# Will this change to a Trainium2 kernel pass its check?

The kernel runs 3 model parts in a row (pe, gru, lumina) on the 8 cores of one Trainium2 chip. It is written with Tile and Bass and kept as a source tree under src/, which a build step joins into one file. The check builds it, runs it in the instruction-level simulator with the race detector on, and compares the outputs with a reference. The source before the change passes.

## The change

~~~diff
--- a/src/common/banks.py
+++ b/src/common/banks.py
@@ -10,7 +10,6 @@
     ("max_first", (1, 2, 3, 4), "att", "att", ("max",)),
     ("score", (3, 4, 5), "att", "att", ("max_first",)),
     ("out", (6, 7), "att", "att", ()),
-    ("mod", (5, 7), "att", "att", ("score", "out")),
     ("own", (1, 2), "att", "att", ("max", "max_first")),
     ("wo0", (0,), "att", "att", ("max",)),
     ("norm0", (1, 2), "att", "att", ("max", "max_first", "own")),
--- a/src/lumina/mod.py
+++ b/src/lumina/mod.py
@@ -1,8 +1,7 @@
-from src.common import banks, vectors
+from src.common import vectors
 from src.common.names import ACT, P
 from src.lumina.config import GAIN_A, GAIN_M, KC, SHIFT_A, SHIFT_M
-BANKS = banks.of("mod")
-THIRD = 384
+AT = 400
 def vector(k, which, c=0, count=1):
     at = KC * which + c
     return k.sb.l_mod[:, :, :].rearrange("p r j -> p (r j)")[:, at : at + count]
@@ -15,30 +14,21 @@
     k.pool.chain(nc.gpsimd.tensor_mul(sb.l_c0[:, :], sb.l_th[:, :], cond))
     k.pool.chain(nc.gpsimd.tensor_add(sb.l_c0[:, :], sb.l_c0[:, :], cond))
     return k.pool.mark(nc.gpsimd.tensor_scalar_mul(sb.l_silu[:, :], sb.l_c0[:, :], 0.5))
-def rows(k, silu, marks, half):
-    nc, sb, n, part = k.nc, k.sb, THIRD, len(marks)
+def columns(k, silu, blocks, bank):
+    nc, sb = k.nc, k.sb
     k.pe.after(k.pool, silu)
-    if part >= 2:
-        k.pe.after(k.act, marks[part - 2])
     for i in range(3):
         k.stream.wait(k.pe, f"l_mod{i}")
-    ps = sb.bank(BANKS[part % 2])[:, 0:n]
-    for c in range(KC // 2 * half, KC // 2 * (half + 1)):
-        j, lhs = c % 4, sb.l_silu[:, c : c + 1].broadcast_to([P, 32])
-        rhs = sb.l_w_mod[:, c, part * n : (part + 1) * n]
-        inst = nc.tensor.matmul(ps[32 * j : 32 * j + 32], lhsT=lhs, rhs=rhs, start=c < 4, stop=c >= KC - 4, skip_group_check=True)
-    if half:
-        k.act.after(k.pe, k.pe.mark(inst))
-        marks.append(k.act.mark(nc.scalar.copy(sb.l_mrow[:, part * n : (part + 1) * n], ps)))
-def columns(k, mark):
-    nc, sb = k.nc, k.sb
-    k.pe.after(k.act, mark)
-    for j in range(9):
-        inst = nc.tensor.matmul(sb.bank(BANKS[1])[:, j : j + 1], lhsT=sb.l_mrow[:, j * P : (j + 1) * P], rhs=sb.k_32th[:, :], start=True, stop=True)
+    for j in blocks:
+        for c in range(KC):
+            out, w = sb.bank(bank)[:, AT + j : AT + j + 1], sb.l_w_mod[:, c, j * P : (j + 1) * P]
+            inst = nc.tensor.matmul(out, lhsT=w, rhs=sb.l_silu[:, c : c + 1], start=(c == 0), stop=(c == KC - 1), skip_group_check=True)
     return k.pe.mark(inst)
-def keep(k, mark):
+def keep(k, blocks, bank, mark):
+    cols, n = slice(blocks.start, blocks.stop), len(blocks)
     k.dve.after(k.pe, mark)
-    return k.dve.mark(k.nc.vector.tensor_add(k.sb.l_modown[:, :], k.sb.bank(BANKS[1])[:, 0:9], vectors.col(k, "lumina_b_mod", 0, 9)))
+    ps = k.sb.bank(bank)[:, AT + blocks.start : AT + blocks.stop]
+    return k.dve.mark(k.nc.vector.tensor_add(k.sb.l_modown[:, cols], ps, vectors.col(k, "lumina_b_mod", blocks.start, n)))
 def send(k, read, past):
     for line, m in (*past, (k.dve, read)):
         k.pool.after(line, m)
--- a/src/lumina/plan.py
+++ b/src/lumina/plan.py
@@ -11,7 +11,6 @@
     ("l_w_up", W0 + 59904, (P, 12, 512), BF, "gru", "l_ff"),
     ("l_w_down", W0 + 72192, (P, 4, 1536), BF, "gru", "l_down"),
     ("l_silu", 3264, (P, 12), BF, "start", "wo"),
-    ("l_mrow", A0 + 52736, (P, 1152), BF, "att", "att"),
     ("l_modown", 3296, (P, 9), F32, "start", "gru"),
     ("l_mod", 3360, (P, 8, 9), F32, "start", "end"),
     ("l_g1", 3648, (P, 12), F32, "start", "end"),
--- a/src/pe/attention.py
+++ b/src/pe/attention.py
@@ -58,14 +58,17 @@
 def outputs(k, job):
     tiles = CHUNKS[job[0]][3] // P
     return k.sb.bank(BANKS_OUT[job[1]])[:, 0 : tiles * EACH].rearrange("p (t e) -> p t e", e=EACH)
+def hold(k, s, job):
+    j, h = job
+    k.pe.after(k.dve, s.divided.get((j - 1, h)))
+    for pair in s.kept.get(j - 1, ()) if h == 1 else ():
+        k.pe.after(*pair)
 def value(k, s, job, t, tiles):
     sb, (j, h) = k.sb, job
     n = CHUNKS[j][3]
     probs, out = (sb.pe_PT0, sb.pe_PT1)[h], outputs(k, job)
     if t == 0:
-        k.pe.after(k.dve, s.divided.get((j - 1, h)))
-        for pair in s.kept.get(j - 1, ()) if h == 1 else ():
-            k.pe.after(*pair)
+        hold(k, s, job)
     for u in range(t, t + tiles):
         inst = softmax.weigh_unit(k, out, sb.pe_va[:, u, h, 0:EACH], probs[:, u, 0:n], s.scored[job, t], u == 0, u == TILES - 1)
     s.weighed[j, h, t + tiles - 1] = k.pe.mark(inst)
@@ -106,7 +109,7 @@
     k.pe.after(k.pool, p.blank)
     k.pe.after(k.act, n.copied[TILES - 1])
     return State(k)
-def run(k, p, s, after_maxes, read):
+def run(k, p, s, after_maxes, ahead, behind):
     for i in (1, 2):
         p.turns[i, 1].hold(k.pe)
     for which in range(2):
@@ -120,12 +123,15 @@
         maxes.pop(0)()
         call()
     k.pe.after(*s.wide_first.read[s.wide_first.count - 1])
-    k.pe.after(k.dve, read[0])
     beside = len(maxes)
     for i in range(len(units) + 2 + TURN):
         for call in later[i]:
             call()
         if i < len(units):
+            job = units[i][0]
+            if i and job not in (units[i - 1][0], JOBS[-1]):
+                hold(k, s, job)
+                ahead(JOBS.index(job), BANKS_OUT[job[1]])
             score(k, s, *units[i])
         if i in p.late:
             p.late[i]()
@@ -140,6 +146,8 @@
             k.pe.after(k.dve, p.values[2])
             value(k, s, job, t, tiles)
             if t + tiles == TILES:
+                if job not in (JOBS[0], JOBS[-1]):
+                    later[i + DIVIDE].append(lambda job=job: behind(JOBS.index(job), BANKS_OUT[job[1]], s.weighed[*job, TILES - 1]))
                 later[i + DIVIDE].append(lambda job=job: divide(k, s, job))
                 if job[1] == 1:
                     later[i + TURN] += [lambda j=job[0]: turn(k, s, j), lambda j=job[0]: keep(k, s, j)]
--- a/src/pe/first.py
+++ b/src/pe/first.py
@@ -1,8 +1,9 @@
 from src.common import banks, rope, vectors
+from src.common.warm import warm
 from src.lumina import mod
 from src.pe import attention, norm, project
 from src.pe.config import CHUNKS, TILES, by_block
-IDLE = {0: 6, 1: 4}
+IDLE = {0: 6, 1: 4, 2: 3, 3: 3}
 def blank(k, i):
     sb, j, h = k.sb, i // 2 % 2, i % 2
     cols = slice(640 * j, 640 * j + 640)
@@ -80,6 +81,8 @@
     f.gain()
     f.turn(3)
     f.bias()
+    f.value_bias()
+    warm(k, project.BANK_SPARE, 3)
     f.stats(4)
     f.columns()
     f.stats(5)
@@ -91,7 +94,6 @@
     f.product(0, 1)
     f.turn(4)
     f.product(0, 0)
-    f.value_bias()
     f.scale(5)
     f.turn(5)
     f.table(0)
--- a/src/pe/layer.py
+++ b/src/pe/layer.py
@@ -41,7 +41,7 @@
         k.pool.after(k.dve, projected.turns[2, 0].raw)
         k.sp.after(k.pool, k.pool.mark(nc.gpsimd.memset(sb.pe_xo[:, 1], 0.0)))
         load.own_rows(k, loads.own)
-        k.stream.each(down, 3, 2, [(k.pe, k.mod)])
+        k.stream.each(down[2:], 3, 2)
     projected.late[2] = load_behind_projections
     def after_maxes():
         own.append(output.Own(k, loads.own, s.wide.read[s.wide.count - 1]))
@@ -49,16 +49,15 @@
         own.append(t)
         products = [lambda m=m: t.products(range(m, m + 2), free) for m in range(0, 8, 2)]
         return [*own[0].calls(), *products, lambda: t.residual(own[0].mark)]
-    def columns():
-        k.mod = mod.columns(k, rows[-1])
-        read.append(mod.keep(k, k.mod))
-    rows, product = [], projected.beside[6]
-    for i in range(6):
-        projected.beside[i] = lambda i=i: mod.rows(k, projected.silu, rows, i % 2)
-    projected.beside[6] = lambda: (product(), columns())
-    attention.run(k, projected, s, after_maxes, read)
-    (own, first_tokens), read = own, read[0]
+    blocks = lambda n: range(2 * n - 2, 9 if n == 4 else 2 * n)
+    def columns(n, bank):
+        k.mod = mod.columns(k, projected.silu, blocks(n), bank)
+    def keep(n, bank, mark):
+        read.append(mod.keep(k, blocks(n), bank, mark))
+    attention.run(k, projected, s, after_maxes, columns, keep)
+    (own, first_tokens), read = own, read[-1]
     k.x.off(k.sp, "mix2")
+    k.stream.each(down[:2], 2, 2, [(k.pe, k.mod)])
     k.stream.each(down_last, 2, 8)
     h2, parts = output.run(k, s, own.mark, first_tokens, lambda i, ready: mlp.first_part(k, i, ready), lambda mark, cols: mlp.move_residual(k, mark, cols))
     mod.send(k, read, [h2])
~~~

## Review

No result precedes this one. The diff rewrites the run loop of src/pe/attention.py, where the new calls ahead, behind and hold are placed. What do the functions around the hunks at lines 58 to 150 do with the output banks and their marks?

~~~text
$ cat -n src/pe/attention.py | sed -n '1,80p'
1	from collections import defaultdict
2	from src.common import banks, softmax, tables
3	from src.common.names import AXIS, P
4	from src.pe.config import CHUNKS, SCALE, TILES
5	PIECES = ((0, 512), (512, 768))
6	BANKS_NARROW, BANKS_WIDE, BANKS_FIRST = banks.of("max")[:1], banks.of("max")[1:2], banks.of("max_first")[::2]
7	BANKS_SCORE, BANKS_OUT, BANKS_EARLY = banks.of("score"), banks.of("out"), banks.of("tile")
8	JOBS = [(j, h) for j in range(len(CHUNKS)) for h in range(2)]
9	LAST = len(CHUNKS) - 1
10	EACH = 65
11	WAIT, SPARE = 2, 11
12	EARLY = 2
13	DIVIDE, TURN = 1, 2
14	class State:
15	    def __init__(self, k):
16	        self.narrow, self.wide, self.wide_first = (softmax.Pass(slots) for slots in (BANKS_NARROW, BANKS_WIDE, BANKS_FIRST))
17	        self.score_ring, self.early_ring = softmax.Pass(BANKS_SCORE), softmax.Pass(BANKS_EARLY)
18	        self.rows, self.scored, self.weighed, self.divided, self.turned, self.kept = {}, {}, {}, {}, {}, {}
19	        self.first, self.maxes, row = [], [], None
20	        for i, job in enumerate(JOBS):
21	            first, second, finish = max_units(k, self, job, i < EARLY)
22	            self.first += first if i < EARLY else []
23	            units = second if i < EARLY else [unit for pair in zip(first, second) for unit in pair]
24	            self.maxes += [*units[:2], *([row] if row else []), *units[2:]]
25	            row = finish
26	        self.maxes += [lambda: None, row]
27	    def early(self, k, count):
28	        for _ in range(count):
29	            self.first.pop(0)()
30	def max_units(k, s, job, early):
31	    sb, nc = k.sb, k.nc
32	    j, h = job
33	    _, _, t0, n, _, _ = CHUNKS[j]
34	    tiles = n // P
35	    m, marks = sb.pe_m1[:, h, 0:tiles], []
36	    def unit(t, i):
37	        k0, width = PIECES[i]
38	        ring = ((s.early_ring if early else s.narrow), (s.wide if s.score_ring.count else s.wide_first))[i]
39	        softmax.max_unit(k, ring, sb.pe_qa[:, h, t0 + t * P : t0 + (t + 1) * P], sb.pe_ka[:, h], k0, width, sb.pe_m2[:, h, t, i : i + 1])
40	        if (t, i) == (tiles - 1, 1):
41	            k.dve.after(*ring.read[ring.count - 1])
42	            marks.append(k.dve.mark(nc.vector.reduce_max(out=m, in_=sb.pe_m2[:, h, 0:tiles], axis=AXIS.X)))
43	    def finish():
44	        s.rows[job] = k.act, softmax.max_rows(k, m, marks[0], tiles, s.narrow, sb.pe_qa[64:65, h, t0 : t0 + n], k.act)
45	    return [lambda t=t: unit(t, 0) for t in range(tiles)], [lambda t=t: unit(t, 1) for t in range(tiles)], finish
46	def units_of(job):
47	    tiles = 512 // CHUNKS[job[0]][3]
48	    return [(job, t, tiles) for t in range(0, TILES, tiles)]
49	def score(k, s, job, t, tiles):
50	    sb, (j, h) = k.sb, job
51	    _, _, t0, n, _, _ = CHUNKS[j]
52	    probs = (sb.pe_PT0, sb.pe_PT1)[h]
53	    if t == 0:
54	        k.pe.after(*s.rows[job])
55	    free = (k.pe, s.weighed.get((j - 1, h, t + tiles - 1)))
56	    keys = [sb.pe_ka[:, h, u * P : (u + 1) * P] for u in range(t, t + tiles)]
57	    s.scored[job, t] = softmax.score_unit(k, s.score_ring, sb.pe_qa[:, h, t0 : t0 + n], keys, n, SCALE, probs[:, t : t + tiles, 0:n], free)
58	def outputs(k, job):
59	    tiles = CHUNKS[job[0]][3] // P
60	    return k.sb.bank(BANKS_OUT[job[1]])[:, 0 : tiles * EACH].rearrange("p (t e) -> p t e", e=EACH)
61	def value(k, s, job, t, tiles):
62	    sb, (j, h) = k.sb, job
63	    n = CHUNKS[j][3]
64	    probs, out = (sb.pe_PT0, sb.pe_PT1)[h], outputs(k, job)
65	    if t == 0:
66	        k.pe.after(k.dve, s.divided.get((j - 1, h)))
67	        for pair in s.kept.get(j - 1, ()) if h == 1 else ():
68	            k.pe.after(*pair)
69	    for u in range(t, t + tiles):
70	        inst = softmax.weigh_unit(k, out, sb.pe_va[:, u, h, 0:EACH], probs[:, u, 0:n], s.scored[job, t], u == 0, u == TILES - 1)
71	    s.weighed[j, h, t + tiles - 1] = k.pe.mark(inst)
72	def divide(k, s, job):
73	    sb, (j, h) = k.sb, job
74	    out = outputs(k, job)
75	    tiles = out.shape[1]
76	    rec = sb.pe_rl[:, h, 0:tiles]
77	    k.dve.after(k.pe, s.weighed[j, h, TILES - 1])
78	    k.dve.after(k.pe, s.turned.get(j - 1))
79	    k.dve.chain(k.nc.vector.reciprocal(rec, out[:, :, 64]))
80	    wide = rec.unsqueeze(2).broadcast_to([P, tiles, 64])
~~~

Those lines show outputs using columns 0 to tiles times 65 of BANKS_OUT[h], and value waiting at t == 0 on divided and, for h == 1, on s.kept. Going on from divide: which bank and columns do turn and keep use, and in which order does the old run issue score, value, divide and turn?

~~~text
$ cat -n src/pe/attention.py | sed -n '80,159p'
80	    wide = rec.unsqueeze(2).broadcast_to([P, tiles, 64])
81	    s.divided[job] = k.dve.mark(k.nc.vector.tensor_mul(sb.pe_mixt[:, 0:tiles, 64 * h : 64 * h + 64], out[:, :, 0:64], wide))
82	def turn(k, s, j):
83	    sb, tiles = k.sb, CHUNKS[j][3] // P
84	    k.pe.after(k.dve, s.divided[j, 1])
85	    for t in range(tiles):
86	        inst = k.nc.tensor.transpose(turned(k, j, t), sb.pe_mixt[:, t], sb.k_ident[:, :])
87	    s.turned[j] = k.pe.mark(inst)
88	def turned(k, j, t):
89	    bank, at = (BANKS_OUT[1 - t], 0) if j == LAST else (BANKS_OUT[1], t)
90	    return k.sb.bank_bf(bank)[:, at * P : (at + 1) * P]
91	def keep(k, s, j):
92	    sb, nc, (_, _, _, n, each, own) = k.sb, k.nc, CHUNKS[j]
93	    s.kept[j] = []
94	    parts = ((0, 1, k.act, nc.scalar.copy), (1, 1, k.dve, nc.vector.tensor_copy)) if j == LAST else ((0, n // P, k.dve, nc.vector.tensor_copy),)
95	    for t, tiles, line, copy in parts:
96	        owners = P // each
97	        src = k.sb.bank_bf(BANKS_OUT[1 - t])[:, 0 : tiles * P].rearrange("p (c w) -> p c w", w=each)
98	        line.after(k.pe, s.turned[j])
99	        s.kept[j].append((line, line.mark(copy(sb.pe_mix[:, owners * t : owners * (t + tiles), own : own + each], src))))
100	    for pair in s.kept[j]:
101	        k.pool.after(*pair)
102	    k.x.scatter(f"mix{j}", sb.pe_mixall[:, :, own : own + each], sb.pe_mix[:, :, own : own + each], apart=j == LAST)
103	def begin(k, p, n):
104	    for which in range(2):
105	        p.turns[0, which].hold(k.pe)
106	    k.pe.after(k.pool, p.blank)
107	    k.pe.after(k.act, n.copied[TILES - 1])
108	    return State(k)
109	def run(k, p, s, after_maxes, read):
110	    for i in (1, 2):
111	        p.turns[i, 1].hold(k.pe)
112	    for which in range(2):
113	        k.pe.after(k.act, p.raw[2, which])
114	    k.pe.after(*s.early_ring.read[s.early_ring.count - 1])
115	    tables.use(k, tables.ATTENTION)
116	    maxes = s.maxes
117	    units = [unit for job in JOBS for unit in units_of(job)]
118	    later, last = defaultdict(list), []
119	    for call in p.beside:
120	        maxes.pop(0)()
121	        call()
122	    k.pe.after(*s.wide_first.read[s.wide_first.count - 1])
123	    k.pe.after(k.dve, read[0])
124	    beside = len(maxes)
125	    for i in range(len(units) + 2 + TURN):
126	        for call in later[i]:
127	            call()
128	        if i < len(units):
129	            score(k, s, *units[i])
130	        if i in p.late:
131	            p.late[i]()
132	        while maxes and len(maxes) > beside - (i + 1 - WAIT) * beside / (len(units) - SPARE - WAIT):
133	            maxes.pop(0)()
134	            if not maxes:
135	                last = after_maxes()
136	        if last:
137	            last.pop(0)()
138	        if 2 <= i < len(units) + 2:
139	            job, t, tiles = units[i - 2]
140	            k.pe.after(k.dve, p.values[2])
141	            value(k, s, job, t, tiles)
142	            if t + tiles == TILES:
143	                later[i + DIVIDE].append(lambda job=job: divide(k, s, job))
144	                if job[1] == 1:
145	                    later[i + TURN] += [lambda j=job[0]: turn(k, s, j), lambda j=job[0]: keep(k, s, j)]
146	    for call in last:
147	        call()
148	    return s
~~~

Lines 82 to 102 show turn writing bf16 columns of BANKS_OUT[1] (both out banks only for LAST) and keep copying them out; the old loop calls divide one and turn two iterations after the last value. From the diff's hunk in src/pe/layer.py: what are down and down_last, and which waits stand before and after run?

~~~text
$ cat -n src/pe/layer.py | sed -n '1,80p'
1	from src.common import consts, tables, vectors
2	from src.common.lines import Batch
3	from src.gru import layer as gru_layer
4	from src.lumina import layer as lumina_layer
5	from src.lumina import load as lumina_load
6	from src.lumina import mod
7	from src.pe import attention, first, load, mlp, output
8	from src.pe.config import TILES
9	class Loads:
10	    def __init__(self, k):
11	        tc = k.tc
12	        self.early, self.late, self.consts, self.qkv = (Batch(tc, n) for n in ("early", "late", "consts", "qkv"))
13	        self.angles, self.own = (Batch(tc, "angles"), Batch(tc, "angles_rest")), Batch(tc, "own")
14	        self.x = [Batch(tc, f"x{t}") for t in range(TILES)]
15	def start(k):
16	    loads = Loads(k)
17	    first, rest = loads.angles
18	    behind = {4: lambda: vectors.load_early(k, loads.early), 5: lambda: load.angles(k, first, slice(0, 4))}
19	    load.x_and_weights(k, loads.x, loads.qkv, behind)
20	    consts.load(k, loads.consts)
21	    tables.use(k, tables.GATES)
22	    load.angles(k, rest, slice(4, TILES))
23	    k.pid = k.nc.partition_id()
24	    for key, out, in_ in lumina_load.mod_weights(k):
25	        k.stream.push(key, out, in_)
26	    vectors.load_late(k, loads.late)
27	    return loads
28	def run(k):
29	    nc, sb = k.nc, k.sb
30	    loads = start(k)
31	    loads.x[TILES - 1].done(k.sp)
32	    down, down_last = load.down_weights(k)
33	    for key, out, in_ in (*load.output_weights(k), *load.up_weights(k)):
34	        k.stream.push(key, out, in_)
35	    projected, s = first.run(k, loads)
36	    own, read = [], []
37	    def load_behind_projections():
38	        k.sp.after(k.pe, projected.last)
39	        k.sp.after(k.pe, projected.turns[2, 0].turned)
40	        k.sp.after(k.dve, projected.turns[2, 0].raw)
41	        k.pool.after(k.dve, projected.turns[2, 0].raw)
42	        k.sp.after(k.pool, k.pool.mark(nc.gpsimd.memset(sb.pe_xo[:, 1], 0.0)))
43	        load.own_rows(k, loads.own)
44	        k.stream.each(down, 3, 2, [(k.pe, k.mod)])
45	    projected.late[2] = load_behind_projections
46	    def after_maxes():
47	        own.append(output.Own(k, loads.own, s.wide.read[s.wide.count - 1]))
48	        t, free = output.Tokens(k, 0, k.dve), [s.narrow.read[s.narrow.count - 1]]
49	        own.append(t)
50	        products = [lambda m=m: t.products(range(m, m + 2), free) for m in range(0, 8, 2)]
51	        return [*own[0].calls(), *products, lambda: t.residual(own[0].mark)]
52	    def columns():
53	        k.mod = mod.columns(k, rows[-1])
54	        read.append(mod.keep(k, k.mod))
55	    rows, product = [], projected.beside[6]
56	    for i in range(6):
57	        projected.beside[i] = lambda i=i: mod.rows(k, projected.silu, rows, i % 2)
58	    projected.beside[6] = lambda: (product(), columns())
59	    attention.run(k, projected, s, after_maxes, read)
60	    (own, first_tokens), read = own, read[0]
61	    k.x.off(k.sp, "mix2")
62	    k.stream.each(down_last, 2, 8)
63	    h2, parts = output.run(k, s, own.mark, first_tokens, lambda i, ready: mlp.first_part(k, i, ready), lambda mark, cols: mlp.move_residual(k, mark, cols))
64	    mod.send(k, read, [h2])
65	    act = mlp.up(k, h2, parts)
66	    tables.use(k, tables.GATES)
67	    for line in (k.act, k.dve):
68	        k.x.departed(line, k.x.so_far())
69	        k.x.off(line, "mix2")
70	    gru_layer.prefetch(k, lumina_load.projection_weights(k))
71	    lumina_layer.prefetch_early(k)
72	    k.gains = mod.gains(k)
73	    entry = gru_layer.Entry(k, gru_layer.small_loads(k, [(k.pe, k.up_done[0])]))
74	    angles = lumina_layer.Angles(k)
75	    y = mlp.down(k, act, entry.chunk)
76	    return y, entry, angles
~~~

The diff names l_w_mod, l_silu, the stream keys l_mod{i} and the constants that fix unit counts. Where in src/ are these tensors placed, loaded, written and waited for, and what are CHUNKS and TILES?

~~~text
$ grep -rnE 'l_w_mod|l_silu|l_mod[0-9{]|l_mrow|k_32th|^CHUNKS|^TILES|l_w_down|l_modown|k\.mod\b|BANK_SPARE' src
src/pe/first.py:15:        self.angles, self.fold, self.marks, self.tables = rope.Tables(k.sb.pe_angx, project.BANK_SPARE), project.Fold(), {}, {}
src/pe/first.py:28:        norm.turn(self.k, self.n, t, banks.of("tile"), project.BANK_SPARE, IDLE.get(t, 0))
src/pe/first.py:59:        k.cols = vectors.turn(k, self.loads.late, project.BANK_SPARE)
src/pe/first.py:152:        f.summed(2, 0, bank=project.BANK_SPARE)
src/pe/config.py:4:TILES = TOKENS // P
src/pe/config.py:8:CHUNKS = ((0, 4, 0, 512, 64, 0), (4, 4, 512, 512, 64, 64), (8, 2, 1024, 256, 32, 128))
src/pe/layer.py:44:        k.stream.each(down, 3, 2, [(k.pe, k.mod)])
src/pe/layer.py:53:        k.mod = mod.columns(k, rows[-1])
src/pe/layer.py:54:        read.append(mod.keep(k, k.mod))
src/pe/project.py:4:BANK_Q, BANK_K, BANKS_TURN, BANK_V, BANK_SPARE = (banks.of(n) for n in ("q", "k", "pair", "v", "spare"))
src/common/consts.py:9:    ("k_32th", 3968, (P, 1), BF, "start", "end"),
src/common/consts.py:27:    nc.gpsimd.memset(sb.k_32th[:, :], 1 / 32)
src/lumina/config.py:5:TILES = TOKENS // P
src/lumina/output.py:6:BANKS, BANKS_SUM, BANKS_NORM, BANK_SPARE = (banks.of(n) for n in ("part", "sum", "l_norm", "warm_wo2"))
src/lumina/output.py:48:    warm(k, BANK_SPARE, 3)
src/lumina/mlp.py:54:        w, out = sb.l_w_down[:, j, m * P : (m + 1) * P], sb.bank(BANKS_DOWN[m % 4])[:, 0:TOKENS]
src/lumina/plan.py:9:    ("l_w_mod", W_DN, (P, 12, 1152), BF, "start", "qkv"),
src/lumina/plan.py:12:    ("l_w_down", W0 + 72192, (P, 4, 1536), BF, "gru", "l_down"),
src/lumina/plan.py:13:    ("l_silu", 3264, (P, 12), BF, "start", "wo"),
src/lumina/plan.py:14:    ("l_mrow", A0 + 52736, (P, 1152), BF, "att", "att"),
src/lumina/plan.py:15:    ("l_modown", 3296, (P, 9), F32, "start", "gru"),
src/lumina/plan.py:77:    "k_mats", "l_mod", "l_recv", "l_x2", "l_h2all", "l_rsall", "l_u", "l_bgu", "l_w_gate", "l_w_up", "l_w_down", "l_sg", "l_hid", "l_send", "l_y", "l_yn",
src/lumina/mod.py:17:    return k.pool.mark(nc.gpsimd.tensor_scalar_mul(sb.l_silu[:, :], sb.l_c0[:, :], 0.5))
src/lumina/mod.py:24:        k.stream.wait(k.pe, f"l_mod{i}")
src/lumina/mod.py:27:        j, lhs = c % 4, sb.l_silu[:, c : c + 1].broadcast_to([P, 32])
src/lumina/mod.py:28:        rhs = sb.l_w_mod[:, c, part * n : (part + 1) * n]
src/lumina/mod.py:32:        marks.append(k.act.mark(nc.scalar.copy(sb.l_mrow[:, part * n : (part + 1) * n], ps)))
src/lumina/mod.py:37:        inst = nc.tensor.matmul(sb.bank(BANKS[1])[:, j : j + 1], lhsT=sb.l_mrow[:, j * P : (j + 1) * P], rhs=sb.k_32th[:, :], start=True, stop=True)
src/lumina/mod.py:41:    return k.dve.mark(k.nc.vector.tensor_add(k.sb.l_modown[:, :], k.sb.bank(BANKS[1])[:, 0:9], vectors.col(k, "lumina_b_mod", 0, 9)))
src/lumina/mod.py:45:    k.x.gather("mod", k.sb.l_mod[:, :, :], k.sb.l_modown[:, :])
src/lumina/fold.py:49:        rows, by = sb.l_brow[:, at : at + n], sb.k_32th[:, :].broadcast_to([P, out.shape[1] if turned else P])
src/lumina/load.py:12:    return [(f"l_mod{i}", k.sb.l_w_mod[:, 4 * i : 4 * i + 4], src[:, 4 * i : 4 * i + 4]) for i in range(3)]
src/lumina/load.py:19:    out.append(("l_down", [(sb.l_w_down[:, c, at : at + 512], src[:, c, at : at + 512]) for c in range(src.shape[1]) for at in range(0, 1536, 512)]))
~~~

src/pe/config.py line 8 shows chunks of 512, 512 and 256 columns; src/lumina/plan.py line 9 puts l_w_mod at W_DN with life start to qkv, and src/pe/layer.py line 44 gates the down loads on k.mod. The diff drops the mod entry of the bank table: who else holds the banks, and where does the W_DN region reach?

~~~text
$ grep -rnE '^    \("[a-z_0-9]+", \(|W_DN|W0 =|A0 =|^    \("pe_w|^TOKENS|def down_weights' src
src/pe/config.py:2:TOKENS, WIDTH, HIDDEN = 1280, 1024, 4096
src/pe/plan.py:3:W_QKV, W_O, W_UP, W_DN, A0 = 4096, 10240, 26624, 92160, 157696
src/pe/plan.py:4:X_TILES = W_DN + 45056
src/pe/plan.py:8:    ("w_qkvg", W_DN + 27648, (P, 3, 8, P), BF, "start", "qkv"),
src/pe/plan.py:11:    ("w_dn_last", W_DN, (P, 32, 2 * P), BF, "att", "l_wo"),
src/pe/plan.py:12:    ("w_dn", W_DN + 16384, (P, 32, DN_COLS), BF, "att", "down"),
src/pe/plan.py:15:    ("pe_hn", W_DN + 33792, (P, 4, 1024), BF, "start", "qkv"),
src/pe/plan.py:18:    ("pe_t2", W_DN + 41984, (P, 2, 512), BF, "start", "qkv"),
src/pe/load.py:27:def down_weights(k):
src/gru/plan.py:2:from src.pe.plan import A0, W_DN
src/gru/plan.py:3:W0 = 4096
src/gru/plan.py:23:    ("g_y1", W_DN + 16384, (P, 2, 768), BF, "gru", "l_wo"),
src/common/banks.py:3:    ("tile", (0, 1), "start", "qkv", ()),
src/common/banks.py:4:    ("q", (2,), "start", "qkv", ()),
src/common/banks.py:5:    ("k", (3,), "start", "qkv", ()),
src/common/banks.py:6:    ("pair", (4, 5), "start", "qkv", ()),
src/common/banks.py:7:    ("v", (6,), "start", "qkv", ()),
src/common/banks.py:8:    ("spare", (7,), "start", "qkv", ()),
src/common/banks.py:9:    ("max", (0, 1, 2), "att", "att", ()),
src/common/banks.py:10:    ("max_first", (1, 2, 3, 4), "att", "att", ("max",)),
src/common/banks.py:11:    ("score", (3, 4, 5), "att", "att", ("max_first",)),
src/common/banks.py:12:    ("out", (6, 7), "att", "att", ()),
src/common/banks.py:13:    ("mod", (5, 7), "att", "att", ("score", "out")),
src/common/banks.py:14:    ("own", (1, 2), "att", "att", ("max", "max_first")),
src/common/banks.py:15:    ("wo0", (0,), "att", "att", ("max",)),
src/common/banks.py:16:    ("norm0", (1, 2), "att", "att", ("max", "max_first", "own")),
src/common/banks.py:17:    ("wo1", (0,), "wo", "wo", ()),
src/common/banks.py:18:    ("norm1", (1, 2), "wo", "wo", ()),
src/common/banks.py:19:    ("up0", (3, 4, 0, 1), "wo", "up", ("wo1", "norm1")),
src/common/banks.py:20:    ("wo2", (5,), "wo", "wo", ()),
src/common/banks.py:21:    ("norm2", (6, 7), "wo", "wo", ()),
src/common/banks.py:22:    ("up", (2, 5, 6, 7), "up", "up", ()),
src/common/banks.py:23:    ("down", (0, 1, 2, 3), "down", "down", ()),
src/common/banks.py:24:    ("rows0", (4, 7), "gru_out", "gru_out", ()),
src/common/banks.py:25:    ("gate_rx", (0, 1), "gru", "gru", ()),
src/common/banks.py:26:    ("gate_z", (2, 3), "gru", "gru", ()),
src/common/banks.py:27:    ("gate_h", (4,), "gru", "gru", ()),
src/common/banks.py:28:    ("state", (5, 6), "down", "gru", ()),
src/common/banks.py:29:    ("warm_gru", (7,), "gru", "gru", ()),
src/common/banks.py:30:    ("shift", (7, 3), "gru", "gru", ("gate_z", "warm_gru")),
(75 lines in all)
~~~

The call load.down_weights at line 32 of src/pe/layer.py leads to src/pe/load.py: which slices of which tensors do down and down_last hold?

~~~text
$ cat -n src/pe/load.py | sed -n '1,75p'
1	from concourse import bass
2	from src.pe.config import TILES
3	from src.pe.plan import DN_COLS
4	def x_and_weights(k, tiles, weights, behind):
5	    names = iter(enumerate(("pe_w_q", "pe_w_k", "pe_w_v")))
6	    for t in range(TILES):
7	        tiles[t].load(k.nc.sync, k.sb.pe_x[:, t], k.ins["pe_x"][t * 128 : (t + 1) * 128, :])
8	        if t in (2, 3, 4):
9	            i, name = next(names)
10	            weights.load(k.nc.sync, k.sb.w_qkv[:, i], k.ins[name][:, :].rearrange("(p k) n -> p k n", k=8))
11	        behind.get(t, lambda: None)()
12	def angles(k, batch, tiles):
13	    for i, name in enumerate(("pe_cos", "pe_sin")):
14	        batch.load(k.nc.sync, k.sb.pe_angn[:, i, tiles], k.ins[name][:, :].rearrange("(t p) d -> p t d", p=128)[:, tiles])
15	def own_rows(k, batch):
16	    nc, sb = k.nc, k.sb
17	    x = k.ins["pe_x"][:, :].rearrange("(i c b) d -> c i b d", c=8, b=16)
18	    mine = x[bass.ds(k.pid, 1)]
19	    batch.load(nc.sync, sb.pe_xo[:, 0], mine[0:1, 0:8].squeeze(0))
20	    batch.load(nc.sync, sb.pe_xo[0:32, 1], mine[0:1, 8:10].squeeze(0))
21	def output_weights(k):
22	    src = k.ins["pe_w_o"][:, :].rearrange("(k p) n -> p k n", p=128)
23	    return [(f"w_o{i}", k.sb.w_o[:, 4 * i : 4 * i + 4], src[:, 4 * i : 4 * i + 4]) for i in range(2)]
24	def up_weights(k):
25	    src = k.ins["pe_w_up"][:, :].rearrange("(k p) (g n) -> p g k n", p=128, n=512)
26	    return [(f"w_up{g}", k.sb.w_up[:, g], src[:, g]) for g in range(8)]
27	def down_weights(k):
28	    src, sb = k.ins["pe_w_down"][:, :].rearrange("(j p) n -> p j n", p=128), k.sb
29	    groups = [slice(4 * g, 4 * g + 4) for g in range(8)]
30	    out = [(f"w_dn{g}", sb.w_dn[:, j], src[:, j, 0:DN_COLS]) for g, j in enumerate(groups)]
31	    return out, [("w_dn_last", sb.w_dn_last[:, :, :], src[:, :, DN_COLS:1024])]
~~~

src/pe/load.py lines 27 to 31 and the plan place w_dn at W_DN + 16384 in eight groups and w_dn_last at W_DN, so both lie on l_w_mod (12 x 1152 x 2 bytes, 27648 from W_DN); whether group 2 is clear depends on DN_COLS. How are stream.each and stream.wait defined, and in which file?

~~~text
$ grep -rnE 'DN_COLS|def each|def push|stream\.(each|push|wait)|class Stream|\.off\(|SPARE_FREE|MARK_SEMS|l_mod' src
src/pe/output.py:41:            k.stream.wait(k.pe, f"w_o{i}")
src/pe/layer.py:25:        k.stream.push(key, out, in_)
src/pe/layer.py:34:        k.stream.push(key, out, in_)
src/pe/layer.py:44:        k.stream.each(down, 3, 2, [(k.pe, k.mod)])
src/pe/layer.py:61:    k.x.off(k.sp, "mix2")
src/pe/layer.py:62:    k.stream.each(down_last, 2, 8)
src/pe/layer.py:69:        k.x.off(line, "mix2")
src/pe/mlp.py:4:from src.pe.plan import DN_COLS
src/pe/mlp.py:7:NOW = DN_COLS // P
src/pe/mlp.py:12:        k.stream.wait(k.pe, f"w_up{j // 4}")
src/pe/mlp.py:70:                    k.stream.wait(k.pe, f"w_dn{j // 4}")
src/pe/mlp.py:83:            k.stream.wait(k.pe, "w_dn_last")
src/pe/plan.py:5:DN_COLS = 6 * P
src/pe/plan.py:12:    ("w_dn", W_DN + 16384, (P, 32, DN_COLS), BF, "att", "down"),
src/pe/load.py:3:from src.pe.plan import DN_COLS
src/pe/load.py:30:    out = [(f"w_dn{g}", sb.w_dn[:, j], src[:, j, 0:DN_COLS]) for g, j in enumerate(groups)]
src/pe/load.py:31:    return out, [("w_dn_last", sb.w_dn_last[:, :, :], src[:, :, DN_COLS:1024])]
src/gru/output.py:18:            k.stream.wait(k.pe, f"g_w_o{i}")
src/gru/steps.py:38:        k.stream.wait(k.pe, f"g_w_back{i}")
src/gru/steps.py:68:        k.stream.wait(k.pe, f"g_w_in{i}")
src/common/stream.py:2:class Stream:
src/common/stream.py:8:    def push(self, key, out, in_, free=(), most=LANES):
src/common/stream.py:21:    def each(self, loads, most, chunks, free=()):
src/lumina/output.py:11:        k.stream.wait(k.pe, f"l_w_o{i}")
src/lumina/layer.py:4:        k.stream.push(key, out, in_, [(k.pe, k.up_done[7])])
src/lumina/layer.py:12:        self.k.x.off(self.k.sp, "nall")
src/lumina/mlp.py:13:            k.stream.wait(k.pe, f"{key}{i_half}")
src/lumina/mlp.py:50:    k.stream.wait(k.pe, "l_down")
src/lumina/plan.py:15:    ("l_modown", 3296, (P, 9), F32, "start", "gru"),
src/lumina/plan.py:16:    ("l_mod", 3360, (P, 8, 9), F32, "start", "end"),
src/lumina/plan.py:75:MIDDLE_USE = ("k_mats", "k_eps", "v_cols", "w_dn_last", "pe_hid", "pe_x2", "pe_y0", "pe_y0n", "g_yT", "g_y1", "l_mod", "l_g2", "l_recv", "l_x2", "l_xT", "l_x2b", "l_c", "l_sq2", "l_rstd", "l_h2", "l_h2all", "l_rsall", "l_w_gate", "l_w_up", "l_sh2", "l_bgu")
src/lumina/plan.py:77:    "k_mats", "l_mod", "l_recv", "l_x2", "l_h2all", "l_rsall", "l_u", "l_bgu", "l_w_gate", "l_w_up", "l_w_down", "l_sg", "l_hid", "l_send", "l_y", "l_yn",
src/lumina/mod.py:8:    return k.sb.l_mod[:, :, :].rearrange("p r j -> p (r j)")[:, at : at + count]
src/lumina/mod.py:24:        k.stream.wait(k.pe, f"l_mod{i}")
src/lumina/mod.py:41:    return k.dve.mark(k.nc.vector.tensor_add(k.sb.l_modown[:, :], k.sb.bank(BANKS[1])[:, 0:9], vectors.col(k, "lumina_b_mod", 0, 9)))
src/lumina/mod.py:45:    k.x.gather("mod", k.sb.l_mod[:, :, :], k.sb.l_modown[:, :])
src/lumina/fold.py:13:            self.k.stream.wait(line, f"l_qkv{i}")
src/lumina/load.py:12:    return [(f"l_mod{i}", k.sb.l_w_mod[:, 4 * i : 4 * i + 4], src[:, 4 * i : 4 * i + 4]) for i in range(3)]
~~~

DN_COLS is 6 x 128 = 768, so a group is 4 x 768 x 2 = 6144 bytes and group 2 begins at W_DN + 16384 + 12288 = 28672, past the end 27648 of l_w_mod; groups 0 and 1 overlap it. The grep pointed to src/common/stream.py: how do each and wait pair semaphores and order loads?

~~~text
$ cat -n src/common/stream.py | sed -n '1,50p'
1	LANES = 6
2	class Stream:
3	    def __init__(self, tc, sp):
4	        self.sp = sp
5	        self.sems = [tc.alloc_semaphore(f"stream_{i}") for i in range(LANES)]
6	        self.count = 0
7	        self.at = {}
8	    def push(self, key, out, in_, free=(), most=LANES):
9	        i, lane = self.count, self.count % LANES
10	        if i >= most:
11	            self.arrived(self.sp, i - most)
12	        for line, mark in free:
13	            self.sp.after(line, mark)
14	        self.sp.e.dma_start(out=out, in_=in_).then_inc(self.sems[lane], 16)
15	        self.at[key] = i
16	        self.count += 1
17	    def pieces(self, key, parts, free=(), most=LANES):
18	        for i, (out, in_) in enumerate(parts):
19	            self.push((key, i), out, in_, free, most)
20	        self.at[key] = self.count - 1, len(parts)
21	    def each(self, loads, most, chunks, free=()):
22	        for key, out, in_ in loads:
23	            parts = [(out[:, i : i + chunks], in_[:, i : i + chunks]) for i in range(0, out.shape[1], chunks)]
24	            self.pieces(key, parts, free, most)
25	    def wait(self, line, key):
26	        last, count = self.at[key] if isinstance(self.at[key], tuple) else (self.at[key], 1)
27	        for i in range(max(last - count + 1, last - LANES + 1), last + 1):
28	            self.arrived(line, i)
29	    def arrived(self, line, i):
30	        lane, value = i % LANES, 16 * (i // LANES + 1)
31	        name = f"stream_{lane}"
32	        if line.seen.get(name, 0) < value:
33	            line.e.wait_ge(self.sems[lane], value)
34	            line.seen[name] = value
~~~

The six later down groups lose the wait on k.mod and go on top of tensors in src/pe/plan.py with life to qkv. Which tensors lie from W_DN + 28672 on, and what lives there?

~~~text
$ cat -n src/pe/plan.py | sed -n '1,70p'
1	from src.common.names import BF, F32, P
2	from src.pe.config import FIRST
3	W_QKV, W_O, W_UP, W_DN, A0 = 4096, 10240, 26624, 92160, 157696
4	X_TILES = W_DN + 45056
5	DN_COLS = 6 * P
6	ROWS = (
7	    ("w_qkv", W_QKV, (P, 3, 8, P), BF, "start", "qkv"),
8	    ("w_qkvg", W_DN + 27648, (P, 3, 8, P), BF, "start", "qkv"),
9	    ("w_o", W_O, (P, 8, 1024), BF, "start", "wo"),
10	    ("w_up", W_UP, (P, 8, 8, 512), BF, "start", "up"),
11	    ("w_dn_last", W_DN, (P, 32, 2 * P), BF, "att", "l_wo"),
12	    ("w_dn", W_DN + 16384, (P, 32, DN_COLS), BF, "att", "down"),
13	    ("pe_x", X_TILES, (P, 10, 1024), BF, "start", "qkv"),
14	    ("pe_hT", A0, (P, 8, 1280), BF, "start", "qkv"),
15	    ("pe_hn", W_DN + 33792, (P, 4, 1024), BF, "start", "qkv"),
16	    ("pe_qb", A0 + 20736, (P, 2, 2, 512), BF, "start", "qkv"),
17	    ("pe_t1", A0 + 26624, (P, 2, 512), BF, "start", "qkv"),
18	    ("pe_t2", W_DN + 41984, (P, 2, 512), BF, "start", "qkv"),
19	    ("pe_cvb", A0 + 28672, (P, P), F32, "start", "qkv"),
20	    ("pe_qa", A0 + 29184, (P, 2, 1280), BF, "start", "att"),
21	    ("pe_ka", A0 + 34304, (P, 2, 1280), BF, "start", "att"),
22	    ("pe_va", A0 + 39424, (P, 10, 2, 66), BF, "start", "att"),
23	    ("pe_cosT", A0 + 44544, (P, 1280), BF, "start", "qkv"),
24	    ("pe_sinT", A0 + 47104, (P, 1280), BF, "start", "qkv"),
25	    ("pe_mixall", A0 + 49664, (P, 8, 160), BF, "start", "wo"),
26	    ("v_bqkv", A0 + 53504, (1, 3, P), BF, "start", "qkv"),
27	    ("pe_angn", A0 + 52224, (P, 2, 10, 32), BF, "start", "qkv"),
28	    ("pe_angx", A0 + 42080, (P, 8, 2, 32, 2), BF, "start", "qkv"),
29	    ("pe_PT0", A0, (P, 10, 512), BF, "att", "att"),
30	    ("pe_PT1", A0 + 10240, (P, 10, 512), BF, "att", "att"),
31	    ("pe_m2", A0 + 20480, (P, 2, 4, 2), F32, "att", "att"),
32	    ("pe_m1", A0 + 20608, (P, 2, 4), BF, "att", "att"),
33	    ("pe_mixt", A0 + 20672, (P, 4, P), BF, "att", "att"),
34	    ("pe_rl", A0 + 21696, (P, 2, 4), F32, "att", "att"),
35	    ("pe_mix", A0 + 24768, (P, 8, 160), BF, "att", "wo"),
36	    ("pe_xo", A0 + 44544, (P, 2, 1024), BF, "att", "att"),
37	    ("pe_x2e", W_QKV, (P, 8, 160), F32, "att", "up"),
38	    ("pe_x2", A0, (P, 8, 160), F32, "up", "l_wo"),
39	    ("pe_c0", A0 + 21728, (P, 8, FIRST), F32, "att", "wo"),
40	    ("pe_x2b0", A0 + 27328, (P, 8, FIRST), BF, "att", "att"),
41	    ("pe_sq0", A0 + 42080, (P, 8, FIRST), BF, "att", "wo"),
42	    ("pe_h2a", A0 + 43104, (P, 8, FIRST), BF, "att", "wo"),
43	    ("pe_rs0", A0 + 52224, (P, 2, FIRST), F32, "att", "wo"),
44	    ("pe_x2b", A0 + 5120, (P, 8, 96), BF, "wo", "wo"),
45	    ("pe_c", A0 + 7680, (P, 8, 64), F32, "wo", "wo"),
46	    ("pe_cb", A0 + 11776, (P, 8, 32), F32, "wo", "wo"),
47	    ("pe_sq", A0 + 12800, (P, 8, 96), BF, "wo", "wo"),
48	    ("pe_h2", A0 + 15360, (P, 8, 96), BF, "wo", "up"),
49	    ("pe_rstd", A0 + 17920, (P, 2, 96), F32, "wo", "wo"),
50	    ("pe_hid", A0 + 29184, (P, 32, 160), BF, "wo", "l_wo"),
51	    ("pe_y0", A0 + 19200, (P, 8, 160), BF, "down", "l_wo"),
52	    ("pe_y0n", A0 + 21760, (P, 2, 1024), BF, "down", "l_wo"),
53	)
~~~

The diff moves value_bias and adds warm in src/pe/first.py, whose last mark guards the loads called from late[2]. What does each step there read and write, and in which bank?

~~~text
$ cat -n src/pe/first.py | sed -n '8,87p'
8	    cols = slice(640 * j, 640 * j + 640)
9	    part, value = ((sb.pe_qa[64:128, h, cols], 0.0), (sb.pe_ka[64:128, h, cols], 1.0), (sb.pe_va[:, :, :, 64:65], 1.0))[i // 4]
10	    k.pool.after(k.pool, k.pool.n)
11	    return k.pool.chain(k.nc.gpsimd.memset(part, value))
12	class First:
13	    def __init__(self, k, loads):
14	        self.k, self.loads, self.n, self.p = k, loads, norm.Norm(), project.Chunks()
15	        self.angles, self.fold, self.marks, self.tables = rope.Tables(k.sb.pe_angx, project.BANK_SPARE), project.Fold(), {}, {}
16	    def stats(self, *tiles):
17	        for t in tiles:
18	            norm.stats(self.k, self.n, t, self.loads.x[t])
19	            norm.rows(self.k, self.n, t)
20	            if t <= 3:
21	                self.blank(t + 2)
22	    def blank(self, *parts):
23	        for i in parts:
24	            self.p.blank = blank(self.k, i)
25	    def scale(self, t):
26	        norm.scale(self.k, self.n, t)
27	    def turn(self, t):
28	        norm.turn(self.k, self.n, t, banks.of("tile"), project.BANK_SPARE, IDLE.get(t, 0))
29	    def bias(self):
30	        for load in (self.loads.qkv, self.loads.early):
31	            load.done(self.k.pe)
32	        project.fold_bias(self.k, self.fold)
33	    def value_bias(self):
34	        project.fold_values(self.k, self.fold)
35	    def columns(self):
36	        project.fold_columns(self.k, self.fold)
37	    def gain(self):
38	        project.fold_gain(self.k, self.fold, self.loads.qkv, self.loads.early)
39	    def ready(self, i):
40	        self.k.pe.after(self.k.act, self.n.copied[min(4 * i + 3, TILES - 1)])
41	        for pair in self.fold.scaled:
42	            self.k.pe.after(*pair)
43	    def product(self, i, which):
44	        project.product(self.k, self.p, i, CHUNKS[i], which, self.fold)
45	    def value_product(self, i, *tiles):
46	        self.marks[i] = project.value_product(self.k, self.p, i, CHUNKS[i], tiles)
47	    def values(self, i):
48	        project.values(self.k, self.p, i, CHUNKS[i], self.marks[i], self.fold.bias)
49	    def spread(self, i, *parts):
50	        sb, c = self.k.sb, CHUNKS[i]
51	        self.loads.angles[min(i, 1)].done(self.k.pool)
52	        jobs = [(sb.pe_angn[:, a, c[0] : c[0] + c[1]], by_block(out, c)) for a, out in enumerate((sb.pe_cosT, sb.pe_sinT))]
53	        self.make = self.angles.spread(self.k, jobs, parts)
54	    def table(self, i):
55	        self.tables[i] = self.make()
56	    def vectors(self):
57	        k = self.k
58	        k.pe.after(k.act, self.angles.copied)
59	        k.cols = vectors.turn(k, self.loads.late, project.BANK_SPARE)
60	        self.p.silu = mod.condition(k, (k.pool, k.cols))
61	        self.angles.copied = k.act.n
62	    def angled(self, i, which):
63	        project.angled(self.k, self.p, i, CHUNKS[i], self.tables[i], which)
64	    def summed(self, i, which, line=None, bank=None):
65	        project.summed(self.k, self.p, i, CHUNKS[i], which, line or self.k.act, bank)
66	def run(k, loads):
67	    f = First(k, loads)
68	    loads.consts.done(k.pe)
69	    f.blank(0, 1)
70	    f.stats(0, 1)
71	    f.scale(0)
72	    f.turn(0)
73	    f.stats(2)
74	    f.scale(1)
75	    f.turn(1)
76	    f.stats(3)
77	    f.scale(2)
78	    f.turn(2)
79	    f.scale(3)
80	    f.gain()
81	    f.turn(3)
82	    f.bias()
83	    f.stats(4)
84	    f.columns()
85	    f.stats(5)
86	    f.spread(0, 0, 1)
87	    f.scale(4)
~~~

src/common/stream.py shows six lanes, with SP waiting, before it issues a load, for the load 'most' places back (six by default). The plan puts w_qkvg, pe_hn, pe_t2 and pe_x under down groups 2 to 7; first.py had not yet shown the tail. Open hazards: these overlaps, banks 5 to 7 without read[0]. What follows in first.py up to beside, late and values?

~~~text
$ cat -n src/pe/first.py | sed -n '88,167p'
88	    f.stats(6)
89	    f.spread(0, 2, 3)
90	    f.ready(0)
91	    f.product(0, 1)
92	    f.turn(4)
93	    f.product(0, 0)
94	    f.value_bias()
95	    f.scale(5)
96	    f.turn(5)
97	    f.table(0)
98	    f.stats(7)
99	    f.spread(1, 0, 1)
100	    f.scale(6)
101	    f.turn(6)
102	    f.value_product(0, 0, 1)
103	    f.stats(8)
104	    f.spread(1, 2, 3)
105	    f.scale(7)
106	    f.turn(7)
107	    f.value_product(0, 2, 3)
108	    f.angled(0, 1)
109	    f.angled(0, 0)
110	    f.stats(9)
111	    f.scale(8)
112	    f.summed(0, 1)
113	    f.summed(0, 0, k.dve)
114	    f.table(1)
115	    f.spread(2, 0, 1, 2, 3)
116	    f.blank(6, 7, 8)
117	    f.ready(1)
118	    f.product(1, 1)
119	    f.turn(8)
120	    f.scale(9)
121	    f.turn(9)
122	    f.angled(1, 1)
123	    f.product(1, 0)
124	    s = attention.begin(k, f.p, f.n)
125	    s.early(k, 2)
126	    f.summed(1, 1)
127	    f.table(2)
128	    f.ready(2)
129	    f.product(2, 1)
130	    f.angled(1, 0)
131	    s.early(k, 2)
132	    f.values(0)
133	    f.summed(1, 0)
134	    f.product(2, 0)
135	    f.angled(2, 1)
136	    s.early(k, 1)
137	    f.vectors()
138	    f.summed(2, 1)
139	    s.early(k, 1)
140	    f.value_product(1, 0, 1)
141	    s.early(k, 2)
142	    f.value_product(1, 2, 3)
143	    f.values(1)
144	    p = f.p
145	    k.norms, p.tables = f.n, f.tables[2]
146	    def value_product():
147	        f.value_product(2, 0, 1)
148	        p.last = f.marks[2]
149	    def queries():
150	        f.angled(2, 0)
151	        k.pe.after(k.pool, k.cols)
152	        f.summed(2, 0, bank=project.BANK_SPARE)
153	    none = lambda: None
154	    p.beside = [*(none,) * 6, value_product]
155	    p.late = {0: queries, 1: lambda: f.values(2)}
156	    return p, s
~~~

src/pe/first.py lines 146 to 155 show value_product(2) as beside[6], with p.last there; queries in late[0] works in the spare bank, values(2) follows in late[1]. Bank 7, value_bias ahead of the new warm, and the turn and raw marks for down[2:] lead to src/pe/project.py. Who reads the spare bank after each write, and on which engine do those marks stand?

~~~text
$ cat -n src/pe/project.py | sed -n '1,80p'
1	from src.common import banks, rope
2	from src.common.names import ACT, ALU, P
3	from src.pe.config import KC
4	BANK_Q, BANK_K, BANKS_TURN, BANK_V, BANK_SPARE = (banks.of(n) for n in ("q", "k", "pair", "v", "spare"))
5	BY_DVE, BY_ACT = range(6), range(6, KC)
6	class Fold:
7	    scaled, bias, cqk = [], 0, 0
8	def fold_bias(k, f):
9	    nc, sb = k.nc, k.sb
10	    ps = sb.bank(BANKS_TURN[0])
11	    for i in range(2):
12	        for c in range(KC):
13	            nc.tensor.matmul(ps[:, i : i + 1], lhsT=sb.w_qkv[:, i, c], rhs=sb.v_ba[:, c : c + 1], start=(c == 0), stop=False)
14	        inst = nc.tensor.matmul(ps[:, i : i + 1], lhsT=sb.v_bqkv[:, i], rhs=sb.k_ones[0:1, 0:1], start=False, stop=True)
15	    f.qk = k.pe.mark(inst)
16	def fold_values(k, f):
17	    nc, sb = k.nc, k.sb
18	    pv = sb.bank(BANKS_TURN[1])[:, 0:P]
19	    for c in range(KC):
20	        nc.tensor.matmul(pv, lhsT=sb.v_ba[:, c : c + 1].broadcast_to([P, P]), rhs=sb.w_qkv[:, 2, c], start=(c == 0), stop=False)
21	    f.v = k.pe.mark(nc.tensor.matmul(pv, lhsT=sb.k_ones[0:1, :], rhs=sb.v_bqkv[:, 2], start=False, stop=True))
22	    k.act.after(k.pe, f.v)
23	    f.bias = k.act.mark(nc.scalar.copy(sb.pe_cvb[:, :], pv))
24	def fold_columns(k, f):
25	    k.dve.after(k.pe, f.qk)
26	    f.cqk = k.dve.mark(k.nc.vector.tensor_copy(k.sb.v_cqk[:, :], k.sb.bank(BANKS_TURN[0])[:, 0:2]))
27	def fold_gain(k, f, weights, early):
28	    nc, sb = k.nc, k.sb
29	    early.done(k.dve)
30	    gains = k.dve.chain(nc.vector.tensor_copy(sb.v_gaf[:, :], sb.v_ga[:, :]))
31	    weights.done(k.act)
32	    k.act.after(k.dve, gains)
33	    for c in BY_ACT:
34	        inst = nc.scalar.activation(out=sb.w_qkvg[:, :, c], in_=sb.w_qkv[:, :, c], func=ACT.Copy, scale=sb.v_gaf[:, c : c + 1])
35	    f.scaled.append((k.act, k.act.mark(inst)))
36	    weights.done(k.dve)
37	    for c in BY_DVE:
38	        inst = nc.vector.tensor_scalar_mul(sb.w_qkvg[:, :, c], sb.w_qkv[:, :, c], sb.v_gaf[:, c : c + 1])
39	    f.scaled.append((k.dve, k.dve.mark(inst)))
40	class Chunks:
41	    def __init__(self):
42	        self.raw, self.angled, self.turns, self.values = {}, {}, {}, {}
43	def product(k, s, i, chunk, which, f):
44	    nc, sb = k.nc, k.sb
45	    _, _, t0, n, _, _ = chunk
46	    ps = sb.bank((BANK_Q, BANK_K)[which])[:, 0:n]
47	    k.pe.after(k.act, s.raw.get((i - 1, which)))
48	    for c in range(KC):
49	        inst = nc.tensor.matmul(ps, lhsT=sb.w_qkvg[:, which, c], rhs=sb.pe_hT[:, c, t0 : t0 + n], start=(c == 0), stop=(c == KC - 1))
50	    k.act.after(k.pe, k.pe.mark(inst))
51	    k.act.after(k.dve, s.angled.get((i - 2, which)))
52	    k.act.after(k.dve, f.cqk)
53	    s.raw[i, which] = k.act.mark(nc.scalar.activation(out=sb.pe_qb[:, i % 2, which, 0:n], in_=ps, func=ACT.Identity, bias=sb.v_cqk[:, which : which + 1], scale=1.0))
54	def value_product(k, s, i, chunk, tiles):
55	    nc, sb = k.nc, k.sb
56	    _, _, t0, n, _, _ = chunk
57	    ps = sb.bank(BANK_V)[:, 0:n]
58	    k.pe.after(k.dve, s.values.get(i - 1))
59	    for t in tiles:
60	        for c in range(KC):
61	            at = t0 + t * P
62	            inst = nc.tensor.matmul(ps[:, t * P : (t + 1) * P], lhsT=sb.pe_hT[:, c, at : at + P], rhs=sb.w_qkvg[:, 2, c], start=(c == 0), stop=(c == KC - 1))
63	    return k.pe.mark(inst)
64	def angled(k, s, i, chunk, tables, which):
65	    sb = k.sb
66	    _, _, t0, n, _, _ = chunk
67	    cols, before = slice(t0, t0 + n), s.turns.get((i - 1, which))
68	    k.dve.after(k.act, tables)
69	    s.angled[i, which] = rope.products(
70	        k, sb.pe_qb[:, i % 2, which, 0:n], (k.act, s.raw[i, which]), sb.pe_cosT[:, cols], sb.pe_sinT[:, cols],
71	        sb.pe_t1[:, which, 0:n], sb.pe_t2[:, which, 0:n], before.turned if before else None,
72	    )
73	def summed(k, s, i, chunk, which, line, bank=None):
74	    sb = k.sb
75	    _, _, t0, n, _, _ = chunk
76	    cols, dst, before = slice(t0, t0 + n), (sb.pe_qa, sb.pe_ka)[which], s.turns.get((i - 1, which))
77	    if before:
78	        before.hold(k.pe)
79	    outs = [(slice(0, 64), dst[0:64, 0, cols], line), (slice(64, 128), dst[0:64, 1, cols], line)]
80	    bank = BANKS_TURN[which] if bank is None else bank
~~~

src/pe/project.py shows fold_values in bank 5 with an ACT copy, the q and k products in banks 2 and 3, and value_product in bank 6; it ended before the lines that read summed's output, so the spare bank's reader was not shown there. Does the changed kernel pass the check when these hazards are weighed?

## Verdict

1. The modulation product moves from banks 5 and 7 before the loop to columns 400 to 408 of banks 6 and 7, ahead of four middle jobs. Outputs end at column 4 x 65 = 260; turned tiles fill 512 bf16, or 256 float columns. There is no overlap.
2. Order: hold waits for divided of the previous chunk and, for h == 1, also for kept. With ten units for each job of the two chunks of 512, job 2 starts at i=20 after divide at 12; job 3 at 30 after keep at 23; job 4 at 40 after divide at 32. No cycle was found. Each behind precedes divide on DVE, and later PE writes wait for divide.
3. A later start=True in the bank spares finished columns, as old mod.py line 37 and project.py lines 11 to 14 need.
4. l_w_mod ends at W_DN+27648. Group 2 starts at 28672; groups 0, 1 and w_dn_last now follow k.mod on SP. Old q, k and v weights are covered by projected.last; t2 by the turn marks likely.
5. For the down groups (most 3 and 2), stream lanes stay ordered by arrived (stream.py lines 10 and 11).
6. Score loses read[0]; lines 110 to 122 still wait for the earlier bank users. Bank 7's reader in late[0] was not read; value's waits on scored and values[2] before i=10 likely cover it.
7. value_bias is only earlier; warm's body and norm.turn stay unread, an open but light risk. The heaviest risk, step 4, comes out safe.

Forecast: passes.

## The check

~~~text
tile_stack_pe_gru_lumina.py: 47 modules, 2404 lines
Relative error of output 0 in the simulator: 2.945e-03
Relative error of output 1 in the simulator: 4.072e-03
Relative error of output 2 in the simulator: 4.546e-03
1 passed
~~~

## What the pass rests on

The check printed 1 passed, with errors of 2.945e-03, 4.072e-03 and 4.546e-03. Safety rests on holding down group 1 (W_DN + 22528 to 28672) back until the columns have read l_w_mod. If group 1 came early, which check would speak first: where in lib/ are the conflicting-read message and RaceCondition raised?

~~~text
$ grep -rnE 'potentially conflicting|RaceCondition|race_detect|detect_race|uninitialized' lib/concourse
(library or docs, not printed)
~~~

The grep showed RaceCondition and its kinds in lib/concourse/race_detector.pyi lines 41 to 54, and a separate switch for uninitialized reads in timeline_sim.py line 176; it did not show which check speaks first. If group 1 joins the early loads at i=2, ahead of the columns, does the kernel fail, and with which message?

The split of the down loads guards l_w_mod. It ends at W_DN+27648, while group 1 spans W_DN+22528 to 28672. The early call in late[2] has no wait on k.mod, so only groups 2 to 7 may go there. With group 1 moved into it, SP issues its two DMA pieces from i=2 on, while the PE columns read l_w_mod at i=10, 20, 30 and 40. Nothing orders the load after those reads, so PE should meet bytes last written through w_dn.

~~~diff
--- a/src/pe/layer.py
+++ b/src/pe/layer.py
@@ -41,7 +41,7 @@
         k.pool.after(k.dve, projected.turns[2, 0].raw)
         k.sp.after(k.pool, k.pool.mark(nc.gpsimd.memset(sb.pe_xo[:, 1], 0.0)))
         load.own_rows(k, loads.own)
-        k.stream.each(down[2:], 3, 2)
+        k.stream.each(down[1:], 3, 2)
     projected.late[2] = load_behind_projections
     def after_maxes():
         own.append(output.Own(k, loads.own, s.wide.read[s.wide.count - 1]))
@@ -57,7 +57,7 @@
     attention.run(k, projected, s, after_maxes, columns, keep)
     (own, first_tokens), read = own, read[-1]
     k.x.off(k.sp, "mix2")
-    k.stream.each(down[:2], 2, 2, [(k.pe, k.mod)])
+    k.stream.each(down[:1], 2, 2, [(k.pe, k.mod)])
     k.stream.each(down_last, 2, 8)
     h2, parts = output.run(k, s, own.mark, first_tokens, lambda i, ready: mlp.first_part(k, i, ready), lambda mark, cols: mlp.move_residual(k, mark, cols))
     mod.send(k, read, [h2])
~~~

The build passes, then the run fails with a bad read: a PE matmul of the modulation columns reads l_w_mod bytes last written through w_dn, potentially conflicting; a data race is the less likely outcome.

~~~text
tile_stack_pe_gru_lumina.py: 47 modules, 2404 lines
E   concourse.bass_interp.WorkerRaceCondition: Worker process crashed during simulation: 1 (exit code 1), 2 (exit code 1), 3 (exit code 1), 4 (exit code 1), 5 (exit code 1), 6 (exit code 1), 7 (exit code 1), 8 (exit code 1)
E   Worker 1 raised bass_rust.RaceCondition: Single-core race (core 0)
E   WRITE(timed_kernel/w_dn_115) without proper synchronization with prior op READ(timed_kernel/l_w_mod_177) which is PE instruction #378, but this WRITE is only synchronized with PE instructions through #312. The current op is SDMA packets on HWDGE queue of SP (qSPDynamicHW) engines 0,1,2,3,4,5,6,7,8,9,10,11,12,13,14,15 (#52 on engine 0).
E   Prior Instruction I-1134 :  PE Matmult out=[dt.float32@psum_banks_set+3984:[[4096, 128], [1, 1]]] in=[dt.bfloat16@timed_kernel/l_silu_181_set+10:[[12, 128], [1, 1]], dt.bfloat16@timed_kernel/l_w_mod_177_set+11520:[[13824, 128], [1, 128]]] start_tensor_calc=False stop_tensor_calc=False tile_size=(128, 128) tile_position=(0, 0)  layer=timed_kernel
E   Current Instruction I-998 :  SP DMACopy wait:S[stream_4]>=32 out=[dt.bfloat16@timed_kernel/w_dn_115_set+3072:[[24576, 128], [768, 2], [1, 768]]] in=[dt.bfloat16@pe_w_down_set+524288:[[1024, 128], [131072, 2], [1, 768]]] queue=qSPDynamicHW mode=Copy oob_is_err=True cce_op=AluOpType.bypass single_packet=False ant_dge_precooked=True  update:S[stream_1]+=16 layer=timed_kernel
E   Prior READ AP: PhysicalAccessPattern(ap=[[13824, 128], [1, 128]], offset=11520, dtype=dt.bfloat16, dynamic_ap_info=None, memref='timed_kernel/l_w_mod_177', memsetref='timed_kernel/l_w_mod_177_set', shape_register=None, bass_ap=None)
E   Current WRITE AP: PhysicalAccessPattern(ap=[[24576, 128], [768, 2], [1, 768]], offset=3072, dtype=dt.bfloat16, dynamic_ap_info=None, memref='timed_kernel/w_dn_115', memsetref='timed_kernel/w_dn_115_set', shape_register=None, bass_ap=None)
E   Shadow view of prior READ:595
E   Shadow view of current WRITE:715
E   Prior Instruction Traceback:
E     File "test_sim_stack_pe_gru_lumina.py", line 1161, in test_tile_stack_pe_gru_lumina
E       _rtest()
E     File "test_sim_stack_pe_gru_lumina.py", line 867, in test_tile_stack_pe_gru_lumina
E       _ret = tile_stack_pe_gru_lumina_kernel(tc, ins, outs)
E     File "src/main.py:35, in tile_stack_pe_gru_lumina_kernel
E       schedule__run(k)
E     File "src/schedule.py:15, in schedule__run
E       schedule__stages(k)
E     File "src/schedule.py:21, in schedule__stages
E       y, entry, angles = pe_layer__run(k)
E     File "src/pe/layer.py:57, in pe_layer__run
E       pe_attention__run(k, projected, s, after_maxes, columns, keep)
E     File "src/pe/attention.py:134, in pe_attention__run
E       ahead(pe_attention__JOBS.index(job), pe_attention__BANKS_OUT[job[1]])
E     File "src/pe/layer.py:54, in columns
E       k.mod = lumina_mod__columns(k, projected.silu, blocks(n), bank)
E     File "src/lumina/mod.py:25, in lumina_mod__columns
E       inst = nc.tensor.matmul(out, lhsT=w, rhs=sb.l_silu[:, c : c + 1], start=(c == 0), stop=(c == lumina_config__KC - 1), skip_group_check=True)
E   Current Instruction Traceback:
E     File "test_sim_stack_pe_gru_lumina.py", line 1161, in test_tile_stack_pe_gru_lumina
E       _rtest()
E     File "test_sim_stack_pe_gru_lumina.py", line 867, in test_tile_stack_pe_gru_lumina
E       _ret = tile_stack_pe_gru_lumina_kernel(tc, ins, outs)
E     File "src/main.py:35, in tile_stack_pe_gru_lumina_kernel
E       schedule__run(k)
E     File "src/schedule.py:15, in schedule__run
E       schedule__stages(k)
E     File "src/schedule.py:21, in schedule__stages
E       y, entry, angles = pe_layer__run(k)
E     File "src/pe/layer.py:57, in pe_layer__run
...
E     File "src/common/stream.py:14, in push
E       self.sp.e.dma_start(out=out, in_=in_).then_inc(self.sems[lane], 16)
E   caused by RuntimeError: in instruction I-998: OpDebugInfo(OpDebugInfoData { op_name: None, tensorizer_id: None, filename: Some("tile_stack_pe_gru_lumina.py"), lineno: Some(148), bass_funcname: Some("common_stream__Stream.push"), kernel_name: Some("test_tile_stack_pe_gru_lumina:timed_kernel"), 
E   (The other workers' errors are in this exception's `raised`, and on stderr.)
1 failed
~~~

## Why

In src/pe/layer.py the call from late[2] loads groups 2 to 7 of w_dn with no wait on k.mod. They start at W_DN+28672, beyond the end of l_w_mod at W_DN+27648. Groups 0 and 1, which overlap it, load after attention.run behind a wait of SP on k.mod. With group 1 moved into the early call the check printed RaceCondition. That try changed both the wait and the place, so the two are not told apart.

The verdict was right. The try slipped in expecting PE to read bytes last written through w_dn: the detector named the w_dn write, synchronized only with PE instructions through #312, against the prior l_w_mod read, #378.

Loads over l_w_mod that SP issued behind a wait on k.mod passed; group 1 issued early without it raced.

Read before the verdict: src/pe/attention.py:1-80, src/pe/attention.py:80-159, src/pe/layer.py:1-80, src/pe/load.py:1-75, src/common/stream.py:1-50, src/pe/plan.py:1-70, src/pe/first.py:8-87, src/pe/first.py:88-167, src/pe/project.py:1-80.
